# Will this change to a Trainium2 kernel pass its check?

The kernel runs 4 model parts in a row (deberta, fastc, griffin, zamba) on the 8 cores of one Trainium2 chip. It is written with Tile and Bass and kept as a source tree under src/, which a build step joins into one file. The check builds it, runs it in the instruction-level simulator with the race detector on, and compares the outputs with a reference. The source before the change passes.

## The change

~~~diff
--- a/src/common/norms.py
+++ b/src/common/norms.py
@@ -5,15 +5,11 @@
 WARM_BANK, WARM = 3, 9
 def spans(first, last):
     return [Span("ln_stats", 24 * 3, first, last, copies=2), Span("ln_mv", 8, first, last, copies=2), Span("ln_rstd", 4, first, last, copies=2)]
-def rstd_of(k, var, n, eps, scale=1.0, on_act=True):
-    nc, r = k.nc, k.sb("ln_rstd", [128, 1], F32)
-    if on_act:
-        nc.scalar.activation(out=r[:n], in_=var, func=ROOT, bias=k[f"eps{eps}"][:n], scale=scale)
-    else:
-        nc.vector.tensor_scalar(out=r[:n], in0=var, scalar1=scale, scalar2=eps, op0=ALU.mult, op1=ALU.add)
-        nc.gpsimd.tensor_tensor(out=r[:n], in0=r[:n], in1=k["neghalf"][:n], op=ALU.pow)
+def rstd_of(k, var, n, eps, scale=1.0):
+    r = k.sb("ln_rstd", [128, 1], F32)
+    k.nc.scalar.activation(out=r[:n], in_=var, func=ROOT, bias=k[f"eps{eps}"][:n], scale=scale)
     return r[:n]
-def layer_stats(k, x, eps, parts=(), add=None, dummies=WARM, jobs=0, on_act=True):
+def layer_stats(k, x, eps, parts=(), add=None, dummies=WARM, jobs=0):
     k.idle(jobs, True)
     warm.keep(k, WARM_BANK, dummies)
     n, width = x.shape
@@ -25,7 +21,7 @@
         for at in range(lo, hi, CHUNK):
             k.nc.vector.bn_stats(out=st[:n, at // CHUNK, :], in_=x[:, at : at + CHUNK])
     k.nc.vector.bn_aggr(out=mv[:n], in_=st[:n].rearrange("p a b -> p (a b)"))
-    return mv[:n, 0:1], rstd_of(k, mv[:n, 1:2], n, eps, on_act=on_act)
+    return mv[:n, 0:1], rstd_of(k, mv[:n, 1:2], n, eps)
 def normalize(k, out, x, mean, rstd):
     k.nc.vector.tensor_scalar(out=out, in0=x, scalar1=mean, scalar2=rstd, op0=ALU.subtract, op1=ALU.mult)
 def affine(k, out, between, x, mean, rstd, gain, bias):
--- a/src/deberta/attention.py
+++ b/src/deberta/attention.py
@@ -33,6 +33,5 @@
     k.stream.advance("d.out", k["d_mixr1"][0:1, 0, 0:16])
     for name in GAINS:
         vectors.spread(k, "d_" + name, k["d_" + name], D, (2, 3))
-        warm.keep(k, 1, 4)
-    warm.keep(k, 1, 4)
+        warm.keep(k, 1, 2)
 
--- a/src/fastc/attention.py
+++ b/src/fastc/attention.py
@@ -1,5 +1,5 @@
 from src.common import softmax, warm
-from src.common.kit import AF, ALU, BF, F32
+from src.common.kit import AF, ALU, BF, F32, ROOT
 from src.fastc import qkv
 from src.fastc.config import EDGE, OWN, RUN, WIN
 HALF = 384
@@ -36,6 +36,10 @@
     softmax.Section(k, [unit(i) for i in range(6)], jobs, banks).run("f_attention", PLAN, tiles)
     k.window.post("mix", out[:, 1:9].rearrange("p s t -> p (s t)"), rearrange="R (a b) (S t) -> S (R b) a t", sizes={"b": RUN})
     k.stream.advance("f.out", k["f_mixr"][0:1, 0, 0:16])
-    k.table(AF.Sigmoid)
-    warm.keep(k, 3, 14)
+    nc.gpsimd.tensor_copy(out=k.sb("tick", [1, 16])[:], in_=k["f_mixr"][0:1, 0, 0:16])
+    k.window.deliver(k["y0"][:])
+    for name in ("g_yu", "g_ri"):
+        k.stream.start_aside(name)
+    k.table(ROOT)
+    warm.keep(k, 3, 9)
 
--- a/src/fastc/conv.py
+++ b/src/fastc/conv.py
@@ -1,14 +1,13 @@
 from src.common import norms
 from src.common.arena import Banks
-from src.common.kit import AF, ALU, F32
+from src.common.kit import AF, ALU, F32, ROOT
 from src.common.matmul import accumulate, narrow, pieces, wide
 from src.fastc.config import D, EDGE, EPS, KD, OWN, TAPS, WIN
 def gated(k):
     nc, cols, w = k.nc, k["f_cols_"], k.stream.get("f_pw1")
     n, hT = k.sb("f_n", [WIN, D]), k.sb("f_hT", [128, KD, WIN])
-    mean, rstd = norms.layer_stats(k, k["f_x2"][:], EPS, dummies=12, on_act=False)
-    k.window.deliver(k["y0"][:])
-    k.stream.start_aside("g_yu")
+    mean, rstd = norms.layer_stats(k, k["f_x2"][:], EPS, dummies=12)
+    k.table(AF.Sigmoid)
     norms.normalize(k, n[:], k["f_x2"][:], mean, rstd)
     norms.turn_affine(k, Banks(k, [4, 5]), n[:], hT, lambda f: cols.at("g_c", f), lambda f: cols.at("b_c", f), order=k["f_perm"][:])
     sig, uT = k.sb("f_sig", [128, KD, WIN], F32), k.sb("f_uT", [128, KD, WIN])
@@ -29,11 +28,13 @@
 def run(k):
     nc, cols = k.nc, k["f_cols_"]
     uT = gated(k)
+    k.table(ROOT)
     ps = k.ps(0, [128, D], F32)
     for f in range(KD):
         accumulate(nc, ps[:OWN, f * 128 : (f + 1) * 128], [(uT[:, f, j : j + OWN], k["f_diag"][:, j, f, :]) for j in range(TAPS)])
     n, sT = k.sb("f_n", [OWN, D]), k.sb("f_sT", [128, KD, OWN])
-    mean, rstd = norms.layer_stats(k, ps[:OWN], EPS, on_act=False)
+    mean, rstd = norms.layer_stats(k, ps[:OWN], EPS)
+    k.table(AF.Silu)
     banks = Banks(k, [4, 5])
     for lo in range(0, KD, 2):
         def silu(_, turned, lo=lo):
@@ -43,6 +44,7 @@
         part = slice(lo * 128, (lo + 2) * 128)
         norms.normalize(k, n[:, part], ps[:OWN, part], mean, rstd)
         norms.turn(k, banks, n[:, part], 2, silu)
+    k.table(ROOT)
     w = k.stream.get("f_pw2")
     parts = pieces(k, (1,), OWN, D)
     narrow(k, parts, lambda f: sT[:, f, :], lambda f: w[:, f, :], KD, (k["f_bpw2"],))
--- a/src/fastc/ffn.py
+++ b/src/fastc/ffn.py
@@ -4,10 +4,10 @@
 from src.common.matmul import pieces
 from src.common.mlp import CHUNK, Block, feed_forward
 from src.fastc.config import D, EPS, KD, KF, OWN
-def block(k, i, x, row, out, between, meanwhile, jobs=0, dummies=0, on_act=True):
+def block(k, i, x, row, out, between, meanwhile, jobs=0, dummies=0):
     nc, cols = k.nc, k["f_cols_"]
     n, hT, hid = k.sb("f_n", [OWN, D]), k.sb("f_hT", [128, KD, OWN]), k.sb(f"f_hid{i}", [128, KF, OWN])
-    mean, rstd = norms.layer_stats(k, x, EPS, dummies=dummies, jobs=jobs, on_act=on_act)
+    mean, rstd = norms.layer_stats(k, x, EPS, dummies=dummies, jobs=jobs)
     norms.normalize(k, n[:], x, mean, rstd)
     norms.turn_affine(k, Banks(k, [4, 5]), n[:], hT, lambda f: cols.at(f"g_f{i}", f), lambda f: cols.at(f"b_f{i}", f))
     k.table(AF.Silu)
@@ -21,5 +21,5 @@
 def first(k, between, meanwhile):
     block(k, 1, k["y0"][:, :D], k["f_bf1"], k.sb("f_x1", [128, D], F32)[:OWN], between, meanwhile, dummies=7)
 def second(k, between):
-    block(k, 2, k["f_x3"][:], k["f_bf2"], k.sb("f_x4", [OWN, D], F32)[:], between, lambda: k.stream.start_aside("g_ri"), jobs=4, on_act=False)
+    block(k, 2, k["f_x3"][:], k["f_bf2"], k.sb("f_x4", [OWN, D], F32)[:], between, lambda: None, jobs=1, dummies=6)
 
--- a/src/fastc/qkv.py
+++ b/src/fastc/qkv.py
@@ -6,7 +6,7 @@
 from src.common.stream import Bundle
 from src.fastc.config import D, EDGE, EPS, HD, KD, OWN, RUN, TOKENS, WIN
 HALF = TOKENS // 2
-WAIT = 40
+WAIT = 24
 def expect(k, root):
     k.t["f_edges"] = every = [k.nc.dram_tensor(f"f_edges{i}", [8 * EDGE, D], F32)[:, :] for i in range(2)]
     k.open(root, hall=k.sb("f_hall", [128, KD // 2, 2 * TOKENS])[:], first=every[0], last=every[1], mix=k.sb("f_mixr", [128, HD // RUN, WIN])[:])
--- a/src/fastc/tail.py
+++ b/src/fastc/tail.py
@@ -3,7 +3,7 @@
 from src.fastc.config import D, EPS, OWN
 def run(k):
     x4 = k["f_x4"]
-    mean, rstd = norms.layer_stats(k, x4[:], EPS, dummies=2, jobs=5)
+    mean, rstd = norms.layer_stats(k, x4[:], EPS, dummies=4, jobs=2)
     n, y1 = k.sb("f_n5", [OWN, D], F32), k.sb("y1", [OWN, D])
     norms.affine(k, y1[:], n[:], x4[:], mean, rstd, k["f_gout"][:], k["f_bout"][:])
 
--- a/src/griffin/mlp.py
+++ b/src/griffin/mlp.py
@@ -21,7 +21,7 @@
         k.nc.scalar.activation(out=gl[:], in_=t[:], func=AF.Gelu_apprx_tanh)
     def unit(self, m):
         self.k.nc.vector.tensor_tensor(out=self.hid[:, m, :], in0=self.ps[m, 1][:], in1=self.gl[m][:], op=ALU.mult)
-    def gated(self, first, second=lambda: None):
+    def gated(self, first=lambda: None, second=lambda: None, third=lambda: None):
         self.product(0, 1)
         self.gate(0)
         self.product(1, 0)
@@ -31,9 +31,10 @@
         self.gate(1)
         self.product(2, 0)
         self.unit(1)
+        second()
         self.product(2, 1)
+        third()
         self.gate(2)
-        second()
         self.unit(2)
     def down(self):
         k, w, hid, part = self.k, self.k.stream.get("g_down"), self.hid, self.k.sb("g_part", [128, KD, HALF])
--- a/src/griffin/plan.py
+++ b/src/griffin/plan.py
@@ -53,6 +53,6 @@
         Load("g_yu", [128, KD, 2 * CH], lambda: channels("w_y", "w_u"), "f.out", "f.ffn2", aside=True),
         whole("g_gate", [128, KD, HID], tiles("w_mgate"), "f.out", "g.end"), whole("g_up", [128, KD, HID], tiles("w_mup"), "f.out", "g.end"),
         whole("g_down", [128, MH, D], tiles("w_mdown"), "f.out", "z.in"), whole("g_wo", [128, KR, 128], tiles("w_o"), "f.out", "g.mlp"),
-        Load("g_ri", [128, KR, 2 * CH], lambda: channels("w_r", "w_i"), "f.conv", "g.gate", aside=True),
+        Load("g_ri", [128, KR, 2 * CH], lambda: channels("w_r", "w_i"), "f.out", "g.gate", aside=True),
     ]
 
--- a/src/griffin/recurrent.py
+++ b/src/griffin/recurrent.py
@@ -45,6 +45,6 @@
         ts = k.sb("g_ts", [128, HALF])
         dve.tensor_tensor(out=ts[:n], in0=trail[i][:n], in1=sides[i][:n], op=ALU.mult)
         sends.append(lambda post=post, ts=ts: post(k, "t", half, ts))
-    k.t["g_trails"], k.t["g_made"] = trail, [keep[0][:], keep[1][:EXT], thi[0][:], trail[0][:], trail[1][:EXT]]
+    k.t["g_trails"], k.t["g_made"] = trail, [keep[0][:], keep[1][:EXT], thi[0][:], trail[0][:]]
     return sends
 
--- a/src/schedule.py
+++ b/src/schedule.py
@@ -81,12 +81,12 @@
     g_inproj.gather(k)
     g_inproj.prepare(k)
     z_inputs.build_rest(k)
-    k.idle(12, True)
+    k.idle(8, True)
     g_inproj.residual(k)
     parts = [g_inproj.project(k, half) for half in range(2)]
     k.window.deliver(k["y1"][:])
     export.store(k, 1, k["y1_root"])
-    k.idle(4)
+    k.idle(3)
     g_channels.expect(k, **z_inproj.destinations(k))
     k.table(AF.Exp)
     sums = [g_recurrent.gates(k, half, banks) for half, banks in enumerate(((0, 1, 2), (3, 6, 7)))]
@@ -99,7 +99,7 @@
     g_output.send_squares(k, 0, g_output.project(k, 0))
     for send in sends[1]:
         send()
-    warm.keep(k, 4, 16)
+    k.idle(7)
     k.t["g_hiddens"] = hiddens = [g_mlp.Hidden(k, half, banks) for banks in [Banks(k, [0, 1, 2, 3])] for half in range(2)]
     hiddens[0].product(0, 0)
     hiddens[0].norm()
@@ -112,13 +112,16 @@
 def zamba(k):
     y2, y3 = [export.columns(k, 2, 2, 128, half) for half in range(2)], [export.tile(k, "y3_all", 256) for _ in range(2)]
     last = k["g_hiddens"][1]
+    squares = []
+    def block():
+        g_mlp.finish(k, 0)
+        squares.append(z_inproj.gather(k))
     last.product(0, 0)
-    last.gated(lambda: None)
+    last.gated(second=block, third=lambda: z_inproj.send_squares(k, squares[0]))
     k.table(ROOT)
     z_inproj.prepare(k)
-    g_mlp.finish(k, 0)
-    z_inproj.gather(k)
     last.down()
+    k.idle(len(k.jobs))
     def behind(i):
         if i == 0:
             z_ssd.split_run(k)
--- a/src/zamba/inproj.py
+++ b/src/zamba/inproj.py
@@ -9,7 +9,9 @@
 def gather(k):
     own = k["y2T"][:, :TOKENS]
     k.window.post("z_h", own, repeat="R p t -> S p R t")
-    k.window.post("z_ss", rms.add_squares(k, "z", 7, rms.squares(k, "z", own, True))[:], repeat="R p t -> S (R p) t")
+    return rms.squares(k, "z", own, True)
+def send_squares(k, sq):
+    k.window.post("z_ss", rms.add_squares(k, "z", 7, sq)[:], repeat="R p t -> S (R p) t")
 def residual(k):
     k.nc.gpsimd.tensor_copy(out=k.sb("z_x", [128, 2, TOKENS])[:], in_=k["z_h"][:, ds((k.rank("gpsimd") % 4) * 2, 2), :])
 def product(k, bank, at, n):
--- a/src/zamba/plan.py
+++ b/src/zamba/plan.py
@@ -8,7 +8,7 @@
 def spans():
     s = Span
     out = [
-        s("z_h", KB * ROW, "g.proj", "z.ssd"), s("z_ss8", 2 * ROW, "g.proj", "z.proj"), s("z_x", 2 * ROW, "z.proj", "z.out"), s("z_wf", KB * COLS * 2, "f.ffn2", "z.ssd"), s("z_gains", 2 * KB * 256, "f.qkv", "g.out"),
+        s("z_h", KB * ROW, "g.proj", "z.ssd"), s("z_ss8", 2 * ROW, "g.proj", "z.proj"), s("z_x", 2 * ROW, "z.proj", "z.out"), s("z_wf", KB * COLS * 2, "f.ffn2", "z.ssd"), s("z_gains", 2 * KB * 256, "f.qkv", "z.in"),
         s("z_diag", TAPS * TILES * 256, "g.in", "z.conv"), s("z_mask", 256, "d.end", "z.ssd"), s("z_sel", HEADS * 256, "d.end", "z.ssd"), s("z_run3", ROW, "d.end", "z.ssd"), s("z_dskip", HEADS * 256, "g.in", "z.ssd"), s("z_one", 4 * TOKENS, "d.end", "z.ssd"),
         s("z_negA", 4, "f.qkv", "z.ssd"), s("z_skip", 4 * HEADS, "g.in"), s("z_dtw", 2 * KB * HEADS * 2, "d.mlp", "z.in"), s("z_skip16", 2 * HEADS, "d.out", "g.in"),
         s("z_gz", 2 * HEADS * ROW, "z.conv", "z.ssd"), s("z_gzo", 2 * HEADS * ROW, "z.conv", "z.ssd"), s("z_t", 2 * ROW, "z.conv", copies=3), s("z_th", 2 * ROW, "z.conv", copies=3), s("z_ct", 2 * ROW, "z.proj", "z.conv", copies=3), s("z_rest", 2 * ROW, "z.proj", "z.conv"), s("z_mid", ROW, "z.proj", "z.conv"), s("z_u", TILES * (TOKENS + PAD + 1) * 2, "z.in", "z.conv"),
@@ -34,7 +34,7 @@
     pg = [((every, every, slice(i * STATE, (i + 1) * STATE)), u[:, :, ds(group + INNER + 2 * i * STATE, STATE)]) for i in range(2)]
     out = [
         Load("z_v", [128, 2 * KB, CH], [((every,) * 3, u[:, :, ds(k.rank("sync") * CH, CH)])], "f.qkv", "g.in"),
-        Load("z_z", [128, 2 * KB, CH], [((every,) * 3, z)], "f.out", "g.out"),
+        Load("z_z", [128, 2 * KB, CH], [((every,) * 3, z)], "f.out", "z.in"),
         Load("z_pg", [128, 2 * KB, 2 * STATE], pg, "f.qkv", "g.in"),
     ]
     return out + [Load("z_wo", [128, HEADS, D], [((every,) * 3, tiles("w_o"))], "z.proj", "z.out")]
~~~

## Review

The change moves stream starts, the window delivery of y0 and the bounds of several spans, and adds a Pool copy and table loads. This look at src/schedule.py, from line 80 on, is to find out where gather, finish, idle and the g_made list are used and what follows them.

~~~text
$ cat -n src/schedule.py | sed -n '80,159p'
80	def griffin(k):
81	    g_inproj.gather(k)
82	    g_inproj.prepare(k)
83	    z_inputs.build_rest(k)
84	    k.idle(12, True)
85	    g_inproj.residual(k)
86	    parts = [g_inproj.project(k, half) for half in range(2)]
87	    k.window.deliver(k["y1"][:])
88	    export.store(k, 1, k["y1_root"])
89	    k.idle(4)
90	    g_channels.expect(k, **z_inproj.destinations(k))
91	    k.table(AF.Exp)
92	    sums = [g_recurrent.gates(k, half, banks) for half, banks in enumerate(((0, 1, 2), (3, 6, 7)))]
93	    sends = [g_recurrent.scan(k, half, sums[half], *parts[half]) for half in range(1)]
94	    for send in sends[0]:
95	        send()
96	    sends.append(g_recurrent.scan(k, 1, sums[1], *parts[1]))
97	    k.table(ROOT)
98	    warm.follow(k, 3, k["g_made"])
99	    g_output.send_squares(k, 0, g_output.project(k, 0))
100	    for send in sends[1]:
101	        send()
102	    warm.keep(k, 4, 16)
103	    k.t["g_hiddens"] = hiddens = [g_mlp.Hidden(k, half, banks) for banks in [Banks(k, [0, 1, 2, 3])] for half in range(2)]
104	    hiddens[0].product(0, 0)
105	    hiddens[0].norm()
106	    squares = []
107	    hiddens[0].gated(lambda: squares.append(g_output.project(k, 1)))
108	    g_output.send_squares(k, 1, squares[0])
109	    k.table(ROOT)
110	    hiddens[0].down()
111	    hiddens[1].norm()
112	def zamba(k):
113	    y2, y3 = [export.columns(k, 2, 2, 128, half) for half in range(2)], [export.tile(k, "y3_all", 256) for _ in range(2)]
114	    last = k["g_hiddens"][1]
115	    last.product(0, 0)
116	    last.gated(lambda: None)
117	    k.table(ROOT)
118	    z_inproj.prepare(k)
119	    g_mlp.finish(k, 0)
120	    z_inproj.gather(k)
121	    last.down()
122	    def behind(i):
123	        if i == 0:
124	            z_ssd.split_run(k)
125	            z_inproj.residual(k)
126	            k.stream.advance("z.proj", k["z_h"][0:1, 0, 0:16])
127	        if i == 3:
128	            z_output.expect(k, *y2, *y3)
129	            z_ssd.token_columns(k)
130	            k.window.deliver(g_mlp.rows(k, 0)[:])
131	            export.store(k, 2, y2[0])
132	    z_inproj.project(k, behind)
133	    z_ssd.scaled_values(k)
134	    z_ssd.products(k)
135	    z_ssd.spreads(k)
136	    z_ssd.fades(k)
137	    def link(h):
138	        if h < 2:
139	            z_ssd.links(k, *((0, 1), (1, 3))[h])
140	    z_inproj.gates(k, link)
141	    mixes = [z_ssd.mix(k, t) for t in range(2)]
142	    g_mlp.finish(k, 1)
143	    squares = [z_ssd.squares(k, t, ps) for t, (ps, _) in enumerate(mixes)]
144	    z_output.project(k, 0, mixes[0][1])
145	    for t in range(2):
146	        z_output.send_squares(k, t, squares[t])
147	    k.window.deliver(g_mlp.rows(k, 1)[:], 1)
148	    export.store(k, 2, y2[1], 256)
149	    k.table(ROOT)
150	    z_output.project(k, 1, mixes[1][1])
151	    z_output.residual_rows(k)
152	    warm.keep(k, 4, 6)
153	    for t in range(2):
154	        k.window.deliver(z_output.finish(k, t)[:], 2 + t)
155	        export.store(k, 3, y3[t], 128 * t)
156	    k.window.close()
157	def run(tc, ins, outs):
158	    k = Kit(tc, ins, outs)
159	    with ExitStack() as stack:
~~~

The printed lines do not show the order of the stages. This look is to find out what the STAGES lists are, where the stream entries start_aside, advance and get are defined and where start_aside and advance are called.

~~~text
$ grep -rnE 'STAGES =|start_aside|\.advance\(|k\.enter|stage\(|def (get|start|advance|deliver|post|open|idle|table|rank)\b' src
src/griffin/config.py:10:STAGES = ["g.in", "g.proj", "g.gate", "g.scan", "g.out", "g.mlp", "g.down", "g.end"]
src/deberta/config.py:10:STAGES = ["d.in", "d.qkv", "d.attn", "d.out", "d.mlp", "d.end"]
src/deberta/inputs.py:22:    k.stream.advance("d.in", count=1, queue=nc.scalar)
src/deberta/inputs.py:34:    k.stream.advance("d.in")
src/deberta/mlp.py:7:    k.stream.advance("d.mlp")
src/deberta/mlp.py:14:    k.stream.advance("d.end")
src/deberta/attention.py:33:    k.stream.advance("d.out", k["d_mixr1"][0:1, 0, 0:16])
src/schedule.py:37:STAGES = D_STAGES + F_STAGES + G_STAGES + Z_STAGES
src/schedule.py:126:            k.stream.advance("z.proj", k["z_h"][0:1, 0, 0:16])
src/schedule.py:164:        stack.enter_context(tc.manual_schedule())
src/common/kit.py:14:    def rank(self, engine):
src/common/kit.py:24:    def table(self, func):
src/common/kit.py:28:    def idle(self, count, act_only=False):
src/common/kit.py:31:    def open(self, *roots, **dsts):
src/common/arena.py:49:        self.sbuf = stack.enter_context(tc.tile_pool(name="arena", bufs=1))
src/common/arena.py:50:        self.psum = stack.enter_context(tc.tile_pool(name="banks", bufs=1, space=bass.MemoryType.PSUM))
src/common/stream.py:32:    def advance(self, stage, after=None, count=99, queue=None):
src/common/stream.py:42:    def start_aside(self, name):
src/common/stream.py:44:    def start(self, load, queue, sem=None):
src/common/stream.py:51:    def get(self, name):
src/common/stream.py:58:    def start(self, *sources):
src/common/exchange.py:24:    def post(self, name, src, **pattern):
src/common/exchange.py:28:    def deliver(self, src, i=0):
src/fastc/config.py:7:STAGES = ["f.ffn1", "f.qkv", "f.attn", "f.out", "f.conv", "f.ffn2", "f.end"]
src/fastc/conv.py:11:    k.stream.start_aside("g_yu")
src/fastc/attention.py:38:    k.stream.advance("f.out", k["f_mixr"][0:1, 0, 0:16])
src/fastc/ffn.py:24:    block(k, 2, k["f_x3"][:], k["f_bf2"], k.sb("f_x4", [OWN, D], F32)[:], between, lambda: k.stream.start_aside("g_ri"), jobs=4, on_act=False)
src/fastc/qkv.py:60:    k.stream.advance("f.qkv", k["f_hall"][0:1, 0, 0:16])
src/zamba/config.py:10:STAGES = ["z.in", "z.proj", "z.conv", "z.ssd", "z.out", "z.end"]
~~~

The lists show the stage order. This look at src/common/arena.py is to find out how the arena places a span and bounds its life.

~~~text
$ cat -n src/common/arena.py | sed -n '1,80p'
1	import random
2	from concourse import bass
3	SBUF_BYTES = 192 * 1024
4	BANK_BYTES = 2048
5	BANKS = 8
6	ALIGN = 32
7	TRIES = 400
8	class Span:
9	    def __init__(self, name, nbytes, first, last=None, copies=1):
10	        self.name, self.first, self.last, self.copies = name, first, last or first, copies
11	        self.nbytes = -(-nbytes // ALIGN) * ALIGN
12	def lay_out(spans, stages):
13	    at = {s: i for i, s in enumerate(stages)}
14	    named = {}
15	    for s in spans:
16	        one = named.setdefault(s.name, (s.nbytes, s.copies, []))
17	        assert one[:2] == (s.nbytes, s.copies) and at[s.first] <= at[s.last], s.name
18	        one[2].append((at[s.first], at[s.last]))
19	    def size(item):
20	        return item[1][0] * item[1][1]
21	    def life(item):
22	        return sum(b - a + 1 for a, b in item[1][2])
23	    seed = random.Random(1)
24	    for _ in range(TRIES):
25	        by_size, by_life, noise = seed.uniform(0.5, 2.5), seed.uniform(0, 3), seed.uniform(0, 1)
26	        order = sorted(named.items(), key=lambda x: -(size(x) ** by_size) * life(x) ** by_life * seed.uniform(1 - noise / 2, 1 + noise))
27	        plan, peak = place(order)
28	        if peak <= SBUF_BYTES:
29	            return plan
30	    use = [sum(size(item) for item in named.items() if any(a <= i <= b for a, b in item[1][2])) // 1024 for i in range(len(stages))]
31	    raise AssertionError(f"no plan fits: KB used by stage are {dict(zip(stages, use))}")
32	def place(items):
33	    placed, plan = [], {}
34	    for name, (nbytes, copies, lives) in items:
35	        size = nbytes * copies
36	        busy = sorted((o, o + n) for o, n, other in placed if any(x <= b and a <= y for a, b in lives for x, y in other))
37	        off = 0
38	        for lo, hi in busy:
39	            if off + size <= lo:
40	                break
41	            off = max(off, hi)
42	        placed.append((off, size, lives))
43	        plan[name] = (off, nbytes, copies)
44	    return plan, max(o + n for o, n, _ in placed)
45	class Arena:
46	    def __init__(self, tc, stack, spans, stages):
47	        self.plan = lay_out(spans, stages)
48	        self.turn = {}
49	        self.sbuf = stack.enter_context(tc.tile_pool(name="arena", bufs=1))
50	        self.psum = stack.enter_context(tc.tile_pool(name="banks", bufs=1, space=bass.MemoryType.PSUM))
51	    def sb(self, name, shape, dtype):
52	        off, nbytes, copies = self.plan[name]
53	        i = self.turn.get(name, 0)
54	        self.turn[name] = i + 1
55	        return self.sbuf.tile(shape, dtype, name=f"{name}_{i}", tag=f"{name}_{i}", offset=off + nbytes * (i % copies))
56	    def ps(self, bank, shape, dtype):
57	        i = self.turn["bank"] = self.turn.get("bank", 0) + 1
58	        return self.psum.tile(shape, dtype, name=f"ps{i}", tag=f"ps{i}", offset=bank * BANK_BYTES)
59	class Banks:
60	    def __init__(self, kit, banks, width=1):
61	        self.kit, self.banks, self.width, self.i = kit, banks, width, 0
62	    def take(self, shape, dtype):
63	        bank = self.banks[self.i % len(self.banks)]
64	        self.i += 1
65	        return self.kit.ps(bank, shape, dtype)
~~~

A plan is searched anew from the spans, with up to 400 seeded orders against 192 KB, so the changed lifetimes can move every offset; what a tile over old bytes waits for is not shown in these lines. This look is to find out where jobs are queued and where idle runs in src/.

~~~text
$ grep -rnE 'later\(|idle\(|jobs|fold_weights|dummies|layer_stats|z_gains|w_z_z|"z_z"|"z_wf"|WAIT|on_act' src
src/griffin/inputs.py:2:from src.common.fold import gains, jobs
src/griffin/inputs.py:29:def fold_weights(k):
src/griffin/inputs.py:31:    for job in jobs(k, wf, lambda: k.stream.get("g_yu"), "g_gains", KB):
src/deberta/output.py:16:    mean, rstd = norms.layer_stats(k, y[:], EPS, parts, k["d_xown"][:], 12)
src/deberta/mlp.py:17:    mean, rstd = norms.layer_stats(k, y[:], EPS, parts, k["d_x1"][:], 3)
src/deberta/attention.py:14:    jobs = qkv.rest(k, banks)
src/deberta/attention.py:28:    jobs |= {"X0": mix(0, 1, 0, Q), "X1": mix(1, 1, 0, Q), "X2": mix(2, 0, 0, LAST), "X3": mix(2, 1, LAST, Q)}
src/deberta/attention.py:30:    softmax.Section(k, units, jobs, banks).run("d_attention", PLAN, tiles, [("x1", outs[:1])])
src/deberta/qkv.py:13:def take_keys(k, i, lo, ps, on_act):
src/deberta/qkv.py:16:    if on_act:
src/deberta/qkv.py:41:    jobs = {f"K{j}": Job(j, lambda j=j, lo=lo: [(ps[j][:64, :Q], key_pairs(k, 1, lo))], out=[(("dve", "act")[j], lambda j=j, lo=lo: take_keys(k, 1, lo, ps[j], j == 1))]) for j, lo in enumerate((0, Q))}
src/deberta/qkv.py:42:    jobs["Q0"] = Job(0, lambda: [(ps[0][:64, :Q], query_pairs(k, 1))], out=[("dve", lambda: take_queries(k, 1, ps[0]))])
src/deberta/qkv.py:43:    return jobs | {f"V{i}": values((i + 1) % 2, 2 * i) for i in range(3)}
src/schedule.py:75:    z_inputs.fold_weights(k)
src/schedule.py:78:    f_ffn.second(k, lambda: (g_inputs.fold_weights(k), k.table(ROOT)))
src/schedule.py:84:    k.idle(12, True)
src/schedule.py:89:    k.idle(4)
src/common/kit.py:12:        self.ranks, self.jobs = {}, []
src/common/kit.py:26:    def later(self, *jobs):
src/common/kit.py:27:        self.jobs += jobs
src/common/kit.py:28:    def idle(self, count, act_only=False):
src/common/kit.py:29:        for _ in range(min(count, len(self.jobs))):
src/common/kit.py:30:            self.jobs.pop(0)(act_only)
src/common/fold.py:7:def jobs(k, out, raw, diag, n_k):
src/common/softmax.py:15:    def __init__(self, q, key, bias, pT, qt, on_act, needs=(), after=None):
src/common/softmax.py:16:        self.q, self.key, self.bias, self.pT, self.qt, self.on_act, self.needs, self.after = q, key, bias, pT, qt, on_act, needs, after
src/common/softmax.py:21:    def __init__(self, k, units, jobs, banks, spare=0):
src/common/softmax.py:23:        self.k, self.nc, self.units, self.jobs, self.counts = k, k.nc, units, jobs, k.counts.take()
src/common/softmax.py:36:                if token in self.jobs:
src/common/softmax.py:37:                    self.multiply(token, self.jobs[token])
src/common/softmax.py:38:                elif token.upper() in self.jobs and token != token.upper():
src/common/softmax.py:39:                    self.take_out(token, self.jobs[token.upper()])
src/common/softmax.py:103:        u, engine = self.units[i], "act" if self.units[i].on_act else "dve"
src/common/softmax.py:108:        inst = self.nc.scalar.copy(out=dst, in_=self.tr[i % 2][:]) if u.on_act else self.nc.vector.tensor_copy(out=dst, in_=self.tr[i % 2][:])
src/common/norms.py:8:def rstd_of(k, var, n, eps, scale=1.0, on_act=True):
src/common/norms.py:10:    if on_act:
src/common/norms.py:16:def layer_stats(k, x, eps, parts=(), add=None, dummies=WARM, jobs=0, on_act=True):
src/common/norms.py:17:    k.idle(jobs, True)
src/common/norms.py:18:    warm.keep(k, WARM_BANK, dummies)
src/common/norms.py:28:    return mv[:n, 0:1], rstd_of(k, mv[:n, 1:2], n, eps, on_act=on_act)
(66 lines in all)
~~~

src/common/kit.py lines 26 to 30 show idle pops queued jobs in order, so fewer jobs per idle postpone work. The 66 lines were cut at 40; they show a function jobs at src/common/fold.py line 7, a fold_weights at src/griffin/inputs.py line 29, and calls of the Zamba and Griffin fold_weights at src/schedule.py lines 75 and 78. This look at src/common/fold.py is to find out what a job emits, on which engine and into which bank.

~~~text
$ cat -n src/common/fold.py | sed -n '1,40p'
1	from src.common.kit import BF, F32
2	from src.common.taps import diagonals
3	BANKS = (4, 5)
4	def gains(k, name, n, col):
5	    diag = k.sb(name, [128, n, 128], BF)
6	    diagonals(k, diag[:], 128, col)
7	def jobs(k, out, raw, diag, n_k):
8	    def one(kt, act_only=False):
9	        w, n = raw(), out.shape[2]
10	        ps = k.ps(BANKS[kt % 2], [128, 512], F32)
11	        for i, part in enumerate((kt, n_k + kt)):
12	            k.nc.tensor.matmul(ps[:, :n], lhsT=k[diag][:, part, :], rhs=w[:, part, :], start=i == 0, stop=i == 1)
13	        if kt % 2 or act_only:
14	            k.nc.scalar.copy(out=out[:, kt, :], in_=ps[:, :n])
15	        else:
16	            k.nc.vector.tensor_copy(out=out[:, kt, :], in_=ps[:, :n])
17	    return [lambda act_only=False, kt=kt: one(kt, act_only) for kt in range(n_k)]
18	def narrow_job(k, out, raw, diag, n_k):
19	    def all_tiles(act_only=False):
20	        w, n = raw(), out.shape[2]
21	        ps = k.ps(BANKS[0], [128, n_k, n], F32)
22	        for kt in range(n_k):
23	            for i, part in enumerate((kt, n_k + kt)):
24	                k.nc.tensor.matmul(ps[:, kt, :], lhsT=k[diag][:, part, :], rhs=w[:, part, :], start=i == 0, stop=i == 1)
25	        if act_only:
26	            k.nc.scalar.copy(out=out, in_=ps[:])
27	        else:
28	            k.nc.vector.tensor_copy(out=out, in_=ps[:])
29	    return all_tiles
~~~

The cut list left the Zamba side unshown. This look is to find out in src/zamba where jobs are queued and where the folded weights, z_z, z_gains and z_wf are read.

~~~text
$ grep -rnE 'later\(|idle\(|jobs|fold|z_gains|z_z"|z_wf|z_v"|z_pg|"z_rest|z_diag' src/zamba
src/zamba/inproj.py:17:    accumulate(k.nc, ps[:n], [(k["z_wf"][:, f, at : at + n], k["z_h"][:, f, :]) for f in range(KB)])
src/zamba/inproj.py:43:        convolve(k, ps[:], k["z_diag"][:, i], u[:, i], TOKENS)
src/zamba/inputs.py:1:from src.common.fold import gains, jobs, narrow_job
src/zamba/inputs.py:32:    gains(k, "z_gains", 2 * KB, lambda i: cols.at("g_a", i))
src/zamba/inputs.py:40:    diag = k.sb("z_diag", [128, TILES, TAPS, 128])
src/zamba/inputs.py:43:def fold_weights(k):
src/zamba/inputs.py:44:    wf = k.sb("z_wf", [128, KB, COLS])
src/zamba/inputs.py:47:    k.later(*jobs(k, part(CH, CH), lambda: k.stream.get("z_v"), "z_gains", KB))
src/zamba/inputs.py:48:    k.later(*jobs(k, part(2 * CH, 2 * STATE), lambda: k.stream.get("z_pg"), "z_gains", KB))
src/zamba/inputs.py:49:    k.later(narrow_job(k, part(2 * CH + 2 * STATE, HEADS), lambda: k["z_dtw"], "z_gains", KB))
src/zamba/inputs.py:50:    k.later(*jobs(k, part(0, CH), lambda: k.stream.get("z_z"), "z_gains", KB))
src/zamba/plan.py:11:        s("z_h", KB * ROW, "g.proj", "z.ssd"), s("z_ss8", 2 * ROW, "g.proj", "z.proj"), s("z_x", 2 * ROW, "z.proj", "z.out"), s("z_wf", KB * COLS * 2, "f.ffn2", "z.ssd"), s("z_gains", 2 * KB * 256, "f.qkv", "g.out"),
src/zamba/plan.py:12:        s("z_diag", TAPS * TILES * 256, "g.in", "z.conv"), s("z_mask", 256, "d.end", "z.ssd"), s("z_sel", HEADS * 256, "d.end", "z.ssd"), s("z_run3", ROW, "d.end", "z.ssd"), s("z_dskip", HEADS * 256, "g.in", "z.ssd"), s("z_one", 4 * TOKENS, "d.end", "z.ssd"),
src/zamba/plan.py:14:        s("z_gz", 2 * HEADS * ROW, "z.conv", "z.ssd"), s("z_gzo", 2 * HEADS * ROW, "z.conv", "z.ssd"), s("z_t", 2 * ROW, "z.conv", copies=3), s("z_th", 2 * ROW, "z.conv", copies=3), s("z_ct", 2 * ROW, "z.proj", "z.conv", copies=3), s("z_rest", 2 * ROW, "z.proj", "z.conv"), s("z_mid", ROW, "z.proj",
src/zamba/plan.py:36:        Load("z_v", [128, 2 * KB, CH], [((every,) * 3, u[:, :, ds(k.rank("sync") * CH, CH)])], "f.qkv", "g.in"),
src/zamba/plan.py:37:        Load("z_z", [128, 2 * KB, CH], [((every,) * 3, z)], "f.out", "g.out"),
src/zamba/plan.py:38:        Load("z_pg", [128, 2 * KB, 2 * STATE], pg, "f.qkv", "g.in"),
src/zamba/ssd.py:17:    rest, mid = k.sb("z_rest", [HEADS, TOKENS], F32), k.sb("z_mid", [HEADS, TOKENS])
~~~

src/zamba/inputs.py lines 47 to 50 queue jobs in the order z_v, z_pg, one narrow job for z_dtw, z_z, and the z_pg span ends at g.in while the idle counts fall. This look at src/zamba/config.py is to find out KB and so how many jobs of each kind there are.

~~~text
$ cat -n src/zamba/config.py | sed -n '1,20p'
1	TOKENS, D, BLOCK, INNER, STATE = 256, 2048, 1024, 4096, 128
2	HEADS, HD = 4, 128
3	CH = HEADS * HD
4	KB = BLOCK // 128
5	TILES = HEADS + 2
6	COLS = 2 * CH + 2 * STATE + HEADS
7	FT = D // 128
8	TAPS, PAD = 4, 3
9	EPS = 1e-5
10	STAGES = ["z.in", "z.proj", "z.conv", "z.ssd", "z.out", "z.end"]
11	ALL = ("core_a", "core_b", "hbm")
12	SPEC = {"zamba_w_z": (None, ALL), "zamba_w_dt": (None, ALL), "zamba_w_o": (ALL, None)}
13	SPEC |= {f"zamba_{v}": (ALL,) for v in ("dt_bias", "a_log", "skip", "g_o")}
~~~

KB is 8, so the queue holds 8 z_v, 8 z_pg, 1 z_dtw and 8 z_z jobs: the changed idles 1, 2 and 8 end inside z_pg while its span ends at g.in, and the later idles 3 and 7 still read it. The Griffin spans help decide who may lie over z_pg. This look at src/griffin/plan.py is to find out the spans that start after g.in and their sizes.

~~~text
$ cat -n src/griffin/plan.py | sed -n '1,60p'
1	from src.common import rms
2	from src.common.arena import Span
3	from src.common.columns import Columns, row, rows_of
4	from src.common.kit import ds
5	from src.common.stream import Load
6	from src.griffin.config import CH, D, HALF, HID, KB, KD, KR, MAIN, MH, OWN, PAD, PART, TAPS, TOKENS
7	ROW = TOKENS * 2
8	HROW = HALF * 2
9	def spans():
10	    s = Span
11	    out = [
12	        s("g_y1T", KB * OWN * 2, "g.in"), s("g_ysq", 512 * 2, "g.in"), s("g_row", OWN * 4, "g.in"), s("g_rs", 768 * 4, "f.ffn2", "g.proj"), s("g_rin", 2 * HROW, "g.proj", copies=2), s("g_ty", 2 * HROW, "g.proj", copies=2),
13	        s("g_h", KB * 768 * 2, "f.ffn2", "g.proj"), s("g_x", ROW, "g.proj", "g.mlp"), s("g_cb", 8, "f.ffn1", "g.proj"), s("g_bt", 4, "f.ffn1"),
14	        s("g_wf", KB * 2 * CH * 2, "f.ffn2", "g.proj"), s("g_gains", 2 * KB * 256, "f.ffn1", "f.ffn2"), s("g_diag", TAPS * 256, "f.ffn1", "g.proj"), s("g_diag_e", TAPS * 64, "f.ffn1", "g.proj"),
15	        s("g_hc", 8, "f.ffn1", "g.scan"), s("g_hb", 16, "f.ffn1", "g.scan"),
16	        s("g_side", HROW, "g.proj", "g.scan", copies=4), s("g_u", (TOKENS + PAD) * 2, "g.in", "g.proj", copies=2), s("g_uc", HROW, "g.proj", "g.scan", copies=4),
17	        s("g_uall", KR * HROW, "f.ffn2", "g.gate", copies=2), s("g_ts", HROW, "g.scan", "g.mlp", copies=4), s("g_tall", KR * HROW, "g.proj", "g.mlp", copies=2),
18	        s("g_x1", 2 * ROW, "g.out", "z.out"), s("g_x1g", HROW, "g.out", "g.mlp", copies=2), s("g_hall", KD * HROW, "g.proj", "g.end", copies=2),
19	        s("g_ss8", 2 * HROW, "g.proj", "g.end", copies=2), s("g_got", KD * HROW, "g.proj", "z.ssd", copies=2),
20	        s("g_t", 2 * HROW, "g.mlp", "g.end", copies=2), s("g_gl", 2 * HROW, "g.mlp", "g.end", copies=2),
21	        s("g_hid", MH * HROW, "g.mlp", "z.in", copies=2), s("g_part", KD * HROW, "g.down", "z.in", copies=2), s("g_y", 2 * HROW, "g.end", "z.ssd", copies=2), s("y2T", ROW, "g.end", "z.out"), s("g_rows", HROW, "z.proj", "z.out", copies=2),
22	    ]
23	    out += [s("g_" + n, 2 * HROW, "g.gate", "g.scan", copies=2) for n in ("thr", "thi", "keep", "q", "iu")] + [s("g_trail", 2 * HROW, "g.gate", "g.scan", copies=4)]
24	    out += Columns.spans("g_cols", 26, "d.out", "f.ffn1", "g.end")
25	    return out + rms.spans("g", HALF, "g.out", "z.ssd", 2)
26	def runs(k, engine):
27	    r = k.rank(engine)
28	    return (r * MAIN, MAIN), (r * PART + 8 * MAIN, PART), (r * PART + 9 * MAIN, PART)
29	def columns(k, engine):
30	    main, *extra = runs(k, engine)
31	    def v(name, run=None):
32	        ap = k.ins["griffin_" + name]
33	        return ap if run is None else ap[ds(*run)]
34	    def taps(run):
35	        return v("taps")[:, ds(*run)]
36	    entries = [("g_a", rows_of(v("g_a"))), ("taps", [(0, taps(main))]), ("taps_e", [(i * PART, taps(e)) for i, e in enumerate(extra)])]
37	    entries += [(n, row(v(n, main))) for n in ("b_y", "b_u", "b_r", "b_i", "rate")] + [(n, row(v(n))) for n in ("b_o", "g_m")]
38	    entries += [(n + m + "_e", row(*(v("b_" + x, e) for x in (n, m) for e in extra))) for n, m in ("yu", "ri")]
39	    return Columns("g_cols", entries + [("rate_e", row(*(v("rate", e) for e in extra)))])
40	def loads(k):
41	    every = slice(None)
42	    def tiles(name):
43	        return k.ins["griffin_" + name].rearrange("(k p) n -> p k n", p=128)
44	    def whole(name, shape, src, when, until):
45	        return Load(name, shape, [((every,) * 3, src)], when, until)
46	    def channels(first, second):
47	        (main, *extra), out, at = runs(k, "gpsimd"), [], 0
48	        for name, run in ((first, main), (second, main), *((n, e) for n in (first, second) for e in extra)):
49	            out.append(((every, every, slice(at, at + run[1])), tiles(name)[:, :, ds(*run)]))
50	            at += run[1]
51	        return out
52	    return [
53	        Load("g_yu", [128, KD, 2 * CH], lambda: channels("w_y", "w_u"), "f.out", "f.ffn2", aside=True),
54	        whole("g_gate", [128, KD, HID], tiles("w_mgate"), "f.out", "g.end"), whole("g_up", [128, KD, HID], tiles("w_mup"), "f.out", "g.end"),
55	        whole("g_down", [128, MH, D], tiles("w_mdown"), "f.out", "z.in"), whole("g_wo", [128, KR, 128], tiles("w_o"), "f.out", "g.mlp"),
56	        Load("g_ri", [128, KR, 2 * CH], lambda: channels("w_r", "w_i"), "f.conv", "g.gate", aside=True),
57	    ]
~~~

The overlap question is open. This look is to find out in docs which page describes a tile whose bytes a newer tile takes and what happens to a later use of the older tile.

~~~text
$ grep -rnE 'overlap|offset=|released|release' docs
(library or docs, not printed)
~~~

The docs grep pointed to docs/trainium-docs/programming-models/02-tile.md lines 29 to 61 on hand placement. This look is to find out what Tile does with a read of a tile whose bytes a newer tile has taken.

~~~text
$ cat -n docs/trainium-docs/programming-models/02-tile.md | sed -n '24,84p'
(library or docs, not printed)
~~~

The Tile page says that, for a tile placed with offset=, Tile holds back the first write until all use of the tiles written before on those bytes is over; so a g.proj tile on z_pg bytes would wait for later jobs. The changed gated callbacks are still open. This look at src/griffin/mlp.py is to find out which banks and tiles finish and the products take when finish runs inside gated.

~~~text
$ cat -n src/griffin/mlp.py | sed -n '1,75p'
1	from src.common import pipeline, rms
2	from src.common.kit import AF, ALU, BF, F32
3	from src.common.matmul import accumulate, add_up
4	from src.common.pipeline import Product
5	from src.griffin.config import D, EPS, HALF, KD, MH, TOKENS
6	N_BANK = 7
7	class Hidden:
8	    def __init__(self, k, half, banks):
9	        self.k, self.half, self.banks, self.ps, self.gl = k, half, banks, {}, {}
10	        self.hid = k.sb("g_hid", [128, MH, HALF])
11	    def product(self, m, up):
12	        k, w = self.k, self.k.stream.get("g_up" if up else "g_gate")
13	        ps = self.ps[m, up] = self.banks.take([128, HALF], F32)
14	        accumulate(k.nc, ps[:], [(w[:, f, m * 128 : (m + 1) * 128], k[f"g_hall{self.half}"][:, f, :]) for f in range(KD)])
15	    def norm(self):
16	        self.rb = self.k.t[f"g_rb{self.half}"] = rms.inverse(self.k, "g", N_BANK, self.k[f"g_ss{self.half}"], D, EPS)
17	    def gate(self, m):
18	        k, t = self.k, self.k.sb("g_t", [128, HALF], F32)
19	        gl = self.gl[m] = k.sb("g_gl", [128, HALF], F32)
20	        k.nc.vector.tensor_tensor(out=t[:], in0=self.ps[m, 0][:], in1=self.rb[:], op=ALU.mult)
21	        k.nc.scalar.activation(out=gl[:], in_=t[:], func=AF.Gelu_apprx_tanh)
22	    def unit(self, m):
23	        self.k.nc.vector.tensor_tensor(out=self.hid[:, m, :], in0=self.ps[m, 1][:], in1=self.gl[m][:], op=ALU.mult)
24	    def gated(self, first, second=lambda: None):
25	        self.product(0, 1)
26	        self.gate(0)
27	        self.product(1, 0)
28	        first()
29	        self.unit(0)
30	        self.product(1, 1)
31	        self.gate(1)
32	        self.product(2, 0)
33	        self.unit(1)
34	        self.product(2, 1)
35	        self.gate(2)
36	        second()
37	        self.unit(2)
38	    def down(self):
39	        k, w, hid, part = self.k, self.k.stream.get("g_down"), self.hid, self.k.sb("g_part", [128, KD, HALF])
40	        products = [Product([(w[:, m, f * 128 : (f + 1) * 128], hid[:, m, :]) for m in range(MH)], part[:, f, :]) for f in range(KD)]
41	        pipeline.run(k, f"g_down{self.half}", products, (4, 5, 6, 7), [w, hid, part], HALF)
42	        k.window.post(f"got{self.half}", part[:], rearrange="R p S t -> S p R t")
43	def finish(k, half):
44	    here = slice(half * HALF, (half + 1) * HALF)
45	    y2T = k["y2T"] if half else k.sb("y2T", [128, TOKENS])
46	    ps, y = k.ps(3 + half, [128, HALF], F32), k.sb("g_y", [128, HALF], F32)
47	    add_up(k, ps[:], k[f"g_got{half}"])
48	    k.nc.vector.tensor_tensor(out=y[:], in0=ps[:], in1=k[f"g_rb{half}"][:], op=ALU.mult)
49	    k.nc.vector.tensor_tensor(out=y2T[:, here], in0=y[:], in1=k["g_x1"][:, here], op=ALU.add)
50	def rows(k, half):
51	    ps, out = k.ps(6, [128, 2, 128], BF), k.sb("g_rows", [128, 2, 128])
52	    for a in range(2):
53	        k.nc.tensor.transpose(ps[:, a, :], k["y2T"][:, half * HALF + a * 128 : half * HALF + (a + 1) * 128], k["ident"][:])
54	    k.nc.vector.tensor_copy(out=out[:], in_=ps[:])
55	    return out
~~~

finish takes bank 3, which product(0, 1) has left. The writers of the tiles that start at g.proj decide whether one precedes idle(3). This look at src/griffin/inproj.py is to find out which g.proj tiles project and residual write before the jobs of idle(3).

~~~text
$ cat -n src/griffin/inproj.py | sed -n '1,70p'
1	from src.common import norms
2	from src.common.arena import Banks
3	from src.common.kit import AF, ALU, F32, ds
4	from src.common.matmul import accumulate
5	from src.common.taps import convolve
6	from src.griffin import channels
7	from src.griffin.config import BLOCK, EPS, EXT, HALF, KB, MAIN, OWN, PAD, TOKENS
8	def expect(k, root):
9	    k.open(root, h=k.sb("g_h", [128, KB // 2, 2 * 768])[:], rs=k.sb("g_rs", [1, 768], F32)[:], **channels.channel_tiles(k, "u"))
10	def gather(k):
11	    nc, y1 = k.nc, k["y1"]
12	    y1T, sq, ss = k.sb("g_y1T", [128, KB // 2, OWN, 2]), k.sb("g_ysq", [OWN, BLOCK]), k.sb("ln_mv", [128, 2], F32)
13	    def evac(lo, ps):
14	        nc.vector.tensor_copy(out=y1T[:].rearrange("p k t j -> p k j t"), in_=ps[:].rearrange("p (k j) t -> p k j t", j=2))
15	    norms.turn(k, Banks(k, [6]), y1[:], KB, evac)
16	    k.window.post("h", y1T[:].rearrange("p k t j -> p k (t j)"), repeat="R p k f -> S p k (R f)")
17	    nc.scalar.activation(out=sq[:], in_=y1[:], func=AF.Square, accum_out=ss[:OWN, 0:1])
18	    rstd = norms.rstd_of(k, ss[:OWN, 0:1], OWN, EPS, 1.0 / BLOCK)
19	    ps, row = k.ps(7, [128, OWN], F32), k.sb("g_row", [1, OWN], F32)
20	    nc.tensor.matmul(ps[:1], lhsT=rstd, rhs=k["ident32"][:OWN, :OWN], start=True, stop=True)
21	    nc.vector.tensor_copy(out=row[:], in_=ps[:1])
22	    k.window.post("rs", row[:], repeat="R p t -> S p (R t)")
23	def spread(k, half):
24	    ps, rb = k.ps(6 + half, [128, HALF], F32), k.sb("g_rin", [128, HALF], F32)
25	    k.nc.tensor.matmul(ps[:], lhsT=k["ones32"][:1], rhs=k["g_rs"][:, half * HALF : (half + 1) * HALF], start=True, stop=True)
26	    k.nc.scalar.copy(out=rb[:], in_=ps[:])
27	    return rb[:]
28	def prepare(k):
29	    k.t["g_us"] = [k.sb("g_u", [128, TOKENS + PAD]) for _ in range(2)]
30	    cols = k["g_cols_"]
31	    for t, n, bias in ((k["g_us"][0], MAIN, cols.at("b_u")), (k["g_us"][1], EXT, cols.at("yu_e", part=slice(EXT, 2 * EXT)))):
32	        k.nc.vector.tensor_scalar(out=t[:n, :PAD], in0=bias.broadcast_to([n, PAD]), scalar1=-1.0, scalar2=None, op0=ALU.mult)
33	def residual(k):
34	    f = k.rank("gpsimd") % 4
35	    own = k["g_h"][:].rearrange("p k (t j) -> p k t j", j=2)[:, ds(f // 2, 1), :TOKENS, ds(f % 2, 1)]
36	    k.nc.gpsimd.tensor_copy(out=k.sb("g_x", [128, TOKENS])[:], in_=own)
37	def project(k, half):
38	    nc, cols, wf, h, u, cb = k.nc, k["g_cols_"], k["g_wf"], k["g_h"], k["g_us"], k["g_cb"]
39	    banks, first = Banks(k, [0, 1, 2, 3]), half * HALF
40	    rb = spread(k, half)
41	    def product(at, n):
42	        ps = banks.take([128, HALF], F32)
43	        accumulate(nc, ps[:n], [(wf[:, f, at : at + n], norms.pair_part(h, f, first, HALF)) for f in range(KB)])
44	        return ps
45	    here = slice(PAD + first, PAD + first + HALF)
46	    side, uc = ([k.sb(name, [128, HALF]) for _ in range(2)] for name in ("g_side", "g_uc"))
47	    pu = product(MAIN, MAIN)
48	    nc.vector.tensor_tensor(out=u[0][:, here], in0=pu[:], in1=rb, op=ALU.mult)
49	    pe = product(2 * MAIN, 2 * EXT)
50	    nc.vector.tensor_tensor(out=u[1][:EXT, here], in0=pe[EXT : 2 * EXT], in1=rb[EXT : 2 * EXT], op=ALU.mult)
51	    conv = Banks(k, [4, 5])
52	    for i, (diag, n, post) in enumerate((("g_diag", MAIN, channels.post_main), ("g_diag_e", EXT, channels.post_extra))):
53	        ps = conv.take([128, HALF], F32)
54	        convolve(k, ps[:n], k[diag][:], u[i][:n, first : first + HALF + PAD], HALF)
55	        nc.vector.tensor_scalar(out=uc[i][:n], in0=ps[:n], scalar1=cb[:n, i : i + 1], scalar2=None, op0=ALU.add)
56	        post(k, "u", half, uc[i])
57	    py = product(0, MAIN)
58	    for i, (ps, n, bias) in enumerate(((py, MAIN, cols.at("b_y")), (pe, EXT, cols.at("yu_e", part=slice(0, EXT))))):
59	        t = k.sb("g_ty", [128, HALF], F32)
60	        nc.vector.tensor_tensor(out=t[:n], in0=ps[:n], in1=rb[:n], op=ALU.mult)
61	        nc.scalar.activation(out=side[i][:n], in_=t[:n], func=AF.Gelu_apprx_tanh, bias=bias, scale=1.0)
62	    return uc, side
~~~

src/griffin/inproj.py lines 26 to 61 write g_rin, g_uc, g_ty and g_side before idle(3). The open weight is w_z_pg: its span ends at g.in while jobs 12 to 16 follow g.proj writes. The offsets of the new plan were not computed.

## Verdict

1. The change postpones fold jobs. src/zamba/inputs.py lines 47 to 50 queue 8 z_v, 8 z_pg, 1 z_dtw and 8 z_z jobs, as KB is 1024 // 128.
2. Before, idles of 4, 5 and 12 ran 21 jobs before project, so the z_pg span ending at g.in (src/zamba/plan.py line 38) held. Now 1, 2 and 8 run 11: jobs 12 to 14 follow project, and 15 and 16 follow g_output.project(k, 0). z_gains and z_z are extended to z.in; z_pg is not.
3. Tiles first live at g.proj, g.gate, g.scan or g.out may be laid on w_z_pg (src/common/arena.py line 36). Project writes g_rin, g_side, g_uc and g_ty. For a tile placed with offset=, Tile holds back the first write until the tile written before on its bytes is used for the last time.
4. finish in gated takes bank 3 after unit(0) has read it; bank 7 serves the squares after the norm. g_yu and g_ri start at f.out, inside their spans. These look closed.
5. Offsets come from a seeded search and were not computed, so an overlap is likely, not shown. Result: deadlock.

Forecast: deadlock.

## The check

~~~text
tile_stack_deberta_fastc_griffin_zamba.py: 50 modules, 2082 lines
E   concourse.bass_interp.DeadlockException: Deadlock detected!
E   Tile g_side_0_3022 (needed by I-3061, InstActivation from src/griffin/inproj.py:61) is waiting for a slot of tag 'g_side_0' (without tag= or offset=, a tile's tag is its name) of pool 'arena' (bufs=1); live tiles on the bytes of that tag's free slots: w_z_pg_0_1622.
E   If tiles on the same bytes must be live at the same time, give one of them other bytes, for example with offset= or a larger ring window.
Core 0 deadlocked waiting for tile slot g_side_0_3022 (space=SB, bytes=65536, tag=Some("g_side_0_arena_97")) in I-3061
(cores stuck: [0]; every core's waits and its program are in check.log)
1 failed
~~~

## Finding the cause

The check answered that a later tile does lie there: g_side_0, written at src/griffin/inproj.py line 61, waits for the bytes of w_z_pg_0_1622. The jobs of z_pg end in idle(7), after g_output.project(k, 0) and before the Hidden tiles of g.mlp. Does a z_pg lifetime up to g.out let the build and the run pass?

The message names g_side_0, needed by the activation at src/griffin/inproj.py line 61, waiting on the bytes of w_z_pg_0_1622. src/zamba/plan.py still ends z_pg at g.in, so src/common/arena.py line 36 may put a g.proj tile on it. The fold queue holds 8 z_v, 8 z_pg, 1 z_dtw and 8 z_z jobs. Before, 4 + 5 + 12 = 21 ran before project, past the 16th, the last of z_pg. The lowered idles give 1 + 2 + 8 = 11, so z_pg jobs 12 to 14 come in idle(3) and 15 and 16 in idle(7), after project. g_side waits for jobs that stand behind its own readers and writers in program order. The cut of the idles, with z_pg left at g.in, set it off.

~~~diff
--- a/src/zamba/plan.py
+++ b/src/zamba/plan.py
@@ -35,7 +35,7 @@
     out = [
         Load("z_v", [128, 2 * KB, CH], [((every,) * 3, u[:, :, ds(k.rank("sync") * CH, CH)])], "f.qkv", "g.in"),
         Load("z_z", [128, 2 * KB, CH], [((every,) * 3, z)], "f.out", "z.in"),
-        Load("z_pg", [128, 2 * KB, 2 * STATE], pg, "f.qkv", "g.in"),
+        Load("z_pg", [128, 2 * KB, 2 * STATE], pg, "f.qkv", "g.out"),
     ]
     return out + [Load("z_wo", [128, HEADS, D], [((every,) * 3, tiles("w_o"))], "z.proj", "z.out")]
 
~~~

The build likely finds a plan, since z_pg adds 16 * 256 * 2 = 8192 bytes to the stages g.proj to g.out only, and no g.proj, g.gate, g.scan or g.out tile can then lie on it. The kernel likely passes; the offsets of the new plan are not known.

~~~text
tile_stack_deberta_fastc_griffin_zamba.py: 50 modules, 2082 lines
Relative error of output 0 in the simulator: 3.491e-03
Relative error of output 1 in the simulator: 4.755e-03
Relative error of output 2 in the simulator: 7.027e-03
Relative error of output 3 in the simulator: 8.076e-03
1 passed
~~~

## Why

Jobs 9 to 16 of the fold queue read w_z_pg. Before the change, 21 jobs ran ahead of g_inproj.project; the lowered idles run 11, so jobs 12 to 16 follow it, in idle(3) and idle(7). The w_z_pg span still ended at g.in, so the arena could lay g.proj tiles on it. The build stopped with g_side_0 (src/griffin/inproj.py line 61) waiting for bytes of w_z_pg_0_1622, whose last reader, job 16, stands behind that write in program order. Ending the span at g.out, the patch's one edit, made the check pass, though it also changed the layout search's input. In these versions the check failed where z_pg jobs ran behind project with the span ending at g.in, and passed where all ran ahead of it or the span reached g.out.

Read before the verdict: src/schedule.py:80-159, src/common/arena.py:1-80, src/common/fold.py:1-40, src/zamba/config.py:1-20, src/griffin/plan.py:1-60, docs/trainium-docs/programming-models/02-tile.md:24-84, src/griffin/mlp.py:1-75, src/griffin/inproj.py:1-70.
